# Will this change to a Trainium2 kernel pass its check?

The kernel runs 3 model parts in a row (nomic, lumina, bloom560) on the 8 cores of one Trainium2 chip. It is written with Tile and Bass and kept as a source tree under src/, which a build step joins into one file. The check builds it, runs it in the instruction-level simulator with the race detector on, and compares the outputs with a reference. The source before the change passes.

## The change

~~~diff
--- a/src/bloom/cache.py
+++ b/src/bloom/cache.py
@@ -1,23 +1,23 @@
 from src.common.lanes import Load
-def load_keys(k):
-    load(k, "k_past", "b_keys")
 def load_values(k):
-    load(k, "v_past", "b_vv")
-def load(k, name, buf):
-    sem, src, dst = Load(k.tc, buf), k.ins["bloom560_" + name], k.at(buf)
+    sem, src, dst = Load(k.tc, "b_vv"), k.ins["bloom560_v_past"], k.at("b_vv")
     for b in range(0, 16, 2):
         to, ap = dst[:, b : b + 2].rearrange("p b h j e -> p (b h) (j e)"), src[b : b + 2].rearrange("b h (p j) e -> p (b h) (j e)", j=4)
-        k.t[buf] = sem.tick(k.nc.sync.dma_start(to, ap))
-def keys(k, seqs, bank, act_only=False):
-    nc, pe, src = k.nc, k.pe, k.at("b_keys")
-    for b in seqs:
+        k.t["b_vv"] = sem.tick(k.nc.sync.dma_start(to, ap))
+def keys(k, bank):
+    nc, pe = k.nc, k.pe
+    for b in range(16):
+        if b % 4 == 0:
+            unit = k.stream.take("b_k")
         at = bank + b % 2
         ps = k.bank(at).rearrange("p (j c) -> p j c", j=4)
-        pe.wait(k.free[at], k.t["b_keys"])
+        pe.wait(k.free[at])
         for j in range(4):
             for h in range(2):
-                inst = nc.tensor.matmul(ps[64 * h : 64 * h + 64, j, :], src[:, b, h, j, :], k.ident, start=True, stop=True)
+                inst = nc.tensor.matmul(ps[64 * h : 64 * h + 64, j, :], unit[:, b % 4 * 2 + h, 64 * j : 64 * j + 64], k.ident, start=True, stop=True)
         done = pe.tick(inst)
-        lane, copy = (k.dve, nc.vector.tensor_copy) if b % 2 and not act_only else (k.act, nc.scalar.copy)
+        if b % 4 == 3:
+            k.stream.release(unit, done)
+        lane, copy = (k.dve, nc.vector.tensor_copy) if b % 2 else (k.act, nc.scalar.copy)
         k.free[at] = lane.do([done], copy, k.at("b_kT")[:, b, :, :], ps)
 
--- a/src/bloom/plan.py
+++ b/src/bloom/plan.py
@@ -2,24 +2,22 @@
 from src.common.arena import pack
 from src.common.names import BF, F32
 from src.common.stream import matrix
-def persist(at, values):
-    return {
-        **pack(at, ("b_kT", (128, 16, 4, 128), BF)),
-        **pack(
-            values, ("b_vv", (128, 16, 2, 4, 64), BF), ("b_bias", (32, 512), F32), ("b_qbd", (128, 512), BF),
-            ("b_sel", (2, 32), BF), ("b_slope", (2, 1), BF), ("b_neg", (32, 1), F32), ("b_bv", (1, 128), BF),
-        ),
-    }
+def persist(at):
+    return pack(at, ("b_vv", (128, 16, 2, 4, 64), BF), ("b_kT", (128, 16, 4, 128), BF))
 def work(at):
     f = (128, KB, 16)
     return pack(
-        at, ("b_part0", f, BF), ("b_x16", f, BF), ("b_x", f, BF), ("b_c", f, F32), ("b_sq", f, BF), ("b_ln", (128, 16), F32), ("b_r", (128, 16), F32), ("b_t", f, F32),
+        at, ("b_bias", (32, 512), F32), ("b_qbd", (128, 512), BF), ("b_sel", (2, 32), BF), ("b_slope", (2, 1), BF), ("b_neg", (32, 1), F32), ("b_bv", (1, 128), BF),
+        ("b_part0", f, BF), ("b_x16", f, BF), ("b_x", f, BF), ("b_c", f, F32), ("b_sq", f, BF), ("b_ln", (128, 16), F32), ("b_r", (128, 16), F32), ("b_t", f, F32),
         ("b_hT", f, BF), ("b_hT2", (128, KB, 16, 2), BF), ("b_kn", (128, 16), BF), ("b_vn", (32, 128), BF), ("b_sc", (32, 513), F32),
         ("b_pn", (32, 513), BF), ("b_negm", (32, 1), F32), ("b_sum", (32, 1), F32), ("b_rec", (32, 1), F32), ("b_last", (32, 1), F32), ("b_diag", (32, 32), BF),
         ("b_pT", (128, 4, 32), BF), ("b_half", (128, 16), F32), ("b_mix", (128, 16), BF), ("b_x1", f, F32), ("b_xb", f, BF),
         ("b_pre", (128, 4, 16), F32), ("b_cube", (128, 4, 16), F32), ("b_tanh", (128, 4, 16), F32), ("b_hid", (128, 4, 16), BF), ("b_part", (128, 128), BF),
         ("b_total", f, F32), ("b_yT", f, BF), ("b_y2", (16, 1024), BF),
     )
+def loads_keys(ins):
+    keys = ins["bloom560_k_past"]
+    return [("b_k", (128, 8, 256), [((0, 0), keys[b : b + 4].rearrange("b h (p j) e -> p (b h) (j e)", j=4))]) for b in range(0, 16, 4)]
 def loads(ins):
     i = lambda n: ins["bloom560_" + n]
     qk = ("b_qk", (128, 8, 256), [(0, i("w_q")), (128, i("w_k"))])
--- a/src/common/attn.py
+++ b/src/common/attn.py
@@ -1,10 +1,10 @@
 from src.common.names import EXP, MAX, MUL, X
 from src.common.warm import warm
 class Attention:
-    def __init__(self, k, prefix, items, kt, finish=None):
-        self.items, self.finish = items, finish
+    def __init__(self, k, prefix, items, kt, mix, finish):
+        self.items, self.mix, self.finish = items, mix, finish
         self.nc, self.k, self.l, self.kt = k.nc, k, k, kt
-        self.b = {n: k.at(n) for n in ("qT", "kT", "v")} | {"mix": k.at(f"{prefix}_mix")}
+        self.b = {n: k.at(n) for n in ("qT", "kT", "v")}
         for n in ("part", "negm", "recip", f"{prefix}_pT"):
             self.b[n[-2:] if n[-2:] == "pT" else n] = [k.at(f"{n}{i}") for i in range(2)]
         self.bank, self.free = k.bank, k.free
@@ -64,11 +64,9 @@
         dve.wait(done)
         got = dve.tick(self.nc.vector.reciprocal(recip[:, 0:n], out[:, :, 64]))
         dve.wait(got)
-        mix = self.b["mix"][:, t0:t1, h * 64 : h * 64 + 64]
-        self.mixed = self.free[bank] = dve.tick(self.nc.vector.tensor_tensor(mix, out[:, :, 0:64], recip[:, 0:n].unsqueeze(2).to_broadcast([128, n, 64]), MUL))
-        if self.finish and h == self.items[-1][0]:
-            yield
-            self.finish(t0, t1, self.mixed)
+        mixed = self.free[bank] = dve.tick(self.nc.vector.tensor_tensor(self.mix(h, t0, t1), out[:, :, 0:64], recip[:, 0:n].unsqueeze(2).to_broadcast([128, n, 64]), MUL))
+        yield
+        self.finish(self.items[i], mixed)
     def run(self, ready):
         n, pe = len(self.items), self.l.pe
         pe.wait(*ready)
--- a/src/common/exchange.py
+++ b/src/common/exchange.py
@@ -8,7 +8,7 @@
 FIRST = ("to core 0", None)
 GROUPS = (
     {"mod": ("l_mod", GATHER), "n_mix": ("n_recv", SCATTER), "z": ("l_zs", GATHER), "y0": ("y0_rows", FIRST)},
-    {"l_mix": ("l_recv", SCATTER), "x16": ("b_x16s", GATHER), **{f"h2_{q}": (f"l_h2_{q}", GATHER) for q in range(5)},
+    {"mixA": ("l_recvA", SCATTER), "mixB": ("l_recvB", SCATTER), "x16": ("b_x16s", GATHER), **{f"h2_{q}": (f"l_h2_{q}", GATHER) for q in range(5)},
      "b_part0": ("b_px", GATHER), **{f"sum{q}": (f"l_sum{q}", SCATTER) for q in range(2)}},
     {"b_mix": ("b_every", GATHER), "b_parts": ("b_parts", GATHER), **{f"sum{q}": (f"l_sum{q}", SCATTER) for q in range(2, 5)},
      **{f"y1_{q}": (f"y1_rows{q}", FIRST) for q in range(5)}},
--- a/src/common/plan.py
+++ b/src/common/plan.py
@@ -4,8 +4,8 @@
 from src.lumina import plan as lumina
 from src.lumina.config import KB, PARTS
 from src.nomic import plan as nomic
-SLOTS, KEPT, ONCE = 28, range(10, 21), range(4)
-BEHIND_KEYS, BEHIND_SCORES, BEHIND_H2 = range(28, 29), range(29, 33), range(33, 34)
+SLOTS, KEPT, ONCE, TURNED = 28, range(10, 21), range(4), range(4, 8)
+BEHIND_OPROJ, BEHIND_SCORES, BEHIND_H2 = range(28, 29), range(29, 33), range(33, 34)
 def whole():
     const = pack(0, ("ident", (128, 128), BF), ("ones", (128, 128), BF), ("rows", (128, 128), BF), ("table", (128, 128), F32), ("eps", (128, 3), F32))
     kept = lumina.persist(end(const))
@@ -14,7 +14,7 @@
     over = pack(end(kept), ("l_sum0", received[0], BF), ("l_sum4", received[4], BF), ("l_rows0", (PARTS[0][1], 1536), BF))
     recv1 = pack(end(folded), ("l_zs", (128, 8, 768), BF), ("n_recv", (96, 8, 160), BF))
     recv2 = pack(
-        end(folded), *((n, (128, 8, 128), BF) for n in ("b_x16s", "b_px", "b_parts")), ("b_every", (128, 8, 16), BF), ("l_mix", (128, 8, 192), BF),
+        end(folded), *((n, (128, 8, 128), BF) for n in ("b_x16s", "b_px", "b_parts")), ("b_every", (128, 8, 16), BF), ("l_mixA", (128, 8, 128), BF), ("l_mixB", (128, 8, 64), BF),
         *((f"l_rows{q}", (PARTS[q][1], 1536), BF) for q in (2, 3)),
     )
     heads = pack(
@@ -25,20 +25,20 @@
     first = nomic.work(end(heads))
     tabs = lumina.tables(end(first))
     second = lumina.work(heads["qT"].at, end(heads))
-    low = bloom.persist(end(second), ring["ring0"].at)
-    third = {**bloom.work(end(low))}
-    sum1 = pack(end(third), ("l_sum1", received[1], BF))
-    h = pack(ring[f"ring{KEPT.stop}"].at, ("l_recv", (128, 8, 192), BF), *((f"l_h2_{q}", shape, BF) for q, shape in received.items()))
+    low = bloom.persist(ring["ring0"].at)
+    third = bloom.work(end(second))
+    sum1 = pack(end(low), ("l_sum1", received[1], BF))
+    h = pack(ring[f"ring{KEPT.stop}"].at, ("l_recvA", (128, 8, 128), BF), ("l_recvB", (128, 8, 64), BF), *((f"l_h2_{q}", shape, BF) for q, shape in received.items()))
     late_slots = {
         f"ring{i}": Buffer(at + 4096 * j, [128, 2048], BF)
-        for at, slots in ((second["b_keys"].end - 4096, BEHIND_KEYS), (low["b_kT"].at, BEHIND_SCORES), (h["l_h2_2"].at, BEHIND_H2))
+        for at, slots in ((second["l_part1"].end, BEHIND_OPROJ), (low["b_kT"].at, BEHIND_SCORES), (h["l_h2_2"].at, BEHIND_H2))
         for j, i in enumerate(slots)
     }
-    assert second["l_part1"].end <= late_slots["ring28"].at and low["b_kT"].end >= late_slots["ring32"].end
-    assert low["b_vv"].end == ring[f"ring{ONCE.stop - 1}"].end
+    assert late_slots["ring28"].end <= end(second) and end(third) <= ring["ring0"].at
+    assert low["b_vv"].end == ring[f"ring{ONCE.stop - 1}"].end and low["b_kT"].end == ring[f"ring{TURNED.stop - 1}"].end == late_slots["ring32"].end
     n_w = {"n_w": Buffer(folded["l_w"].at, [128, 3, 6, 192], BF)}
-    rows = {f"l_rows{q}": Buffer({**over, **recv2}[n].at, [PARTS[q][1], 1536], BF) for q, n in ((1, "l_mix"), (4, "l_rows0"))}
-    late = {f"l_sum{q}": Buffer(h[n].at, list(received[q]), BF) for q, n in ((2, "l_h2_1"), (3, "l_recv"))}
+    rows = {f"l_rows{q}": Buffer({**over, **recv2}[n].at, [PARTS[q][1], 1536], BF) for q, n in ((1, "l_mixA"), (4, "l_rows0"))}
+    late = {f"l_sum{q}": Buffer(h[n].at, list(received[q]), BF) for q, n in ((2, "l_h2_1"), (3, "l_recvA"))}
     assert late["l_sum3"].end <= h["l_h2_1"].at and late["l_sum2"].end <= h["l_h2_2"].at
     assert end(over) <= end(folded) and end(tabs) <= ring["ring0"].at and end(h) <= SLAB
     assert end(sum1) <= ring[f"ring{KEPT.start}"].at, f"{end(sum1)} past slot {KEPT.start} at {ring[f'ring{KEPT.start}'].at}"
@@ -49,5 +49,5 @@
 def loads(ins):
     n_o, n_ffn = nomic.loads(ins)
     l_qkv, l_o, l_ffn = lumina.loads(ins)
-    return lumina.loads_mod(ins) + n_o + n_ffn[:18] + l_qkv + n_ffn[18:], l_o + l_ffn + bloom.loads(ins)
+    return lumina.loads_mod(ins) + n_o + n_ffn[:18] + l_qkv + n_ffn[18:] + bloom.loads_keys(ins), l_o + l_ffn + bloom.loads(ins), "b_k"
 
--- a/src/common/stream.py
+++ b/src/common/stream.py
@@ -16,8 +16,8 @@
         self.held = None
         self.issued = self.taken = 0
         self.ready, self.slot = {}, {}
-    def add(self, early, late):
-        self.loads, self.late = early + late, len(early)
+    def add(self, early, late, apart):
+        self.loads, self.late, self.apart = early + late, len(early), apart
     def hold(self, name):
         self.held = next(i for i, load in enumerate(self.loads) if load[0] == name)
     def go(self, name, *tickets):
@@ -40,7 +40,9 @@
         end = len(self.loads) if self.held is None else self.held
         while self.issued < min(most, end):
             i = self.issued
-            if i < self.late:
+            if self.loads[i][0] == self.apart:
+                slots = [s for s in self.free if s[0] in self.kept]
+            elif i < self.late:
                 slots = list(self.free)
             elif self.once:
                 slots = [s for s in self.free if s[0] in self.once]
@@ -55,9 +57,11 @@
             lane.wait(ticket)
             view = self._view(i)
             _, shape, pieces = self.loads[i]
-            for col, src in pieces:
-                dst, src = view[:, :, col : col + src.shape[1]], src.rearrange("(k p) c -> p k c", p=shape[0])
-                self.ready[i] = self.sems[self.slot[i]].tick(lane.engine.dma_start(dst, src))
+            for at, src in pieces:
+                if len(src.shape) == 2:
+                    at, src = (0, at), src.rearrange("(k p) c -> p k c", p=shape[0])
+                (p0, col), (p, _, c) = at, src.shape
+                self.ready[i] = self.sems[self.slot[i]].tick(lane.engine.dma_start(view[p0 : p0 + p, :, col : col + c], src))
             self.issued += 1
     def take(self, name, *lanes):
         i = self.taken
--- a/src/lumina/attend.py
+++ b/src/lumina/attend.py
@@ -1,5 +1,9 @@
 from src.common.attn import Attention
 from src.lumina.config import ITEMS, KT
 def run(k):
-    Attention(k, "l", ITEMS, KT).run([*k.t["heads"], k.t["zeroed"]])
+    first, last = k.at("l_mixA"), k.at("l_mixB")
+    mix = lambda h, t0, t1: first[:, t0:t1, 64 * h : 64 * h + 64] if h < 2 else last[:, t0:t1, :]
+    before = [i for i in ITEMS if i[0] < 2][-1]
+    finish = lambda item, mixed: k.section.finish(k.pool, [first], mixed) if item == before else None
+    Attention(k, "l", ITEMS, KT, mix, finish).run([*k.t["heads"], k.t["zeroed"]])
 
--- a/src/lumina/oproj.py
+++ b/src/lumina/oproj.py
@@ -1,42 +1,48 @@
-from src.bloom.cache import keys
-from src.common.linear import Weights, project
+from src.bloom import setup
+from src.common.linear import Weights
 from src.common.names import ADD, BF, MUL
 from src.common.norm import Norm
 from src.lumina.config import EPS, KB, OWN, PARTS
 from src.lumina.mod import mod
-def transpose_mix(k):
+FIRST = 8
+def turn(k, received, first, bank, lane):
     nc, pe = k.nc, k.pe
-    flat = k.at("l_recv")[:].rearrange("p r e -> p (r e)")
-    k.t["l_mT"] = {}
-    for g in range(3):
-        ps = k.bank(g, BF)[:, 0:512]
-        pe.wait(k.free[g])
-        for i in range(4):
-            b = 4 * g + i
-            inst = nc.tensor.transpose(ps[:, i * 128 : i * 128 + 128], flat[:, b * 128 : b * 128 + 128], k.ident)
-        done = pe.tick(inst)
-        lane, copy = (k.act, nc.scalar.copy) if g == 1 else (k.dve, nc.vector.tensor_copy)
-        lane.wait(done)
-        k.free[g] = k.t["l_mT"][g] = lane.tick(copy(k.at("l_mT")[:, 4 * g : 4 * g + 4, :].rearrange("p b c -> p (b c)"), ps))
+    flat, ps = received[:].rearrange("p r e -> p (r e)"), k.bank(bank, BF)[:, 0:512]
+    offset = 0 if first < FIRST else 128 * FIRST
+    pe.wait(k.free[bank])
+    for i in range(4):
+        col = 128 * (first + i) - offset
+        inst = nc.tensor.transpose(ps[:, i * 128 : i * 128 + 128], flat[:, col : col + 128], k.ident)
+    copy = nc.scalar.copy if lane is k.act else nc.vector.tensor_copy
+    k.free[bank] = lane.do([pe.tick(inst)], copy, k.at("l_mT")[:, first : first + 4, :].rearrange("p b c -> p (b c)"), ps)
+    return k.free[bank]
+def products(k, w, o, blocks):
+    out = k.bank(o % 3)[:, 128 * (o // 3) : 128 * (o // 3) + 128]
+    for b in blocks:
+        inst = k.nc.tensor.matmul(out, w.at(b, 128 * (o % 4)), k.at("l_mT")[:, b, :], start=o < 3 and b == 0, stop=b == KB - 1, skip_group_check=True)
+    return inst, out
 def run(k):
     nc, pe, act, dve = k.nc, k.pe, k.act, k.dve
-    keys(k, range(8), 2)
-    transpose_mix(k)
-    x, xT, xb, mT = k.at("l_res"), k.at("l_xT"), k.at("l_xb"), k.at("l_mT")
-    w, gate = Weights(k, "l_o", 3, 4, 512), mod(k, 2)
+    x, xT, xb = k.at("l_res"), k.at("l_xT"), k.at("l_xb")
+    chunks, gate = [Weights(k, "l_o", 3, 4, 512) for _ in range(3)], mod(k, 2)
     norm = Norm(k, x, k.at("l_c"), k.at("l_sq"), k.at("l_ln")[:], k.at("l_r")[:], KB, OWN, 3, EPS, (6, 7))
-    pe.wait(*k.t["l_mT"].values())
+    pe.wait(turn(k, k.at("l_recvA"), 0, 3, dve), turn(k, k.at("l_recvA"), 4, 4, act), *(k.free[b] for b in range(3)))
     for o in range(KB):
         if o % 4 == 0:
-            w.take()
-        b = o % 2
+            chunks[o // 4].take()
+        products(k, chunks[o // 4], o, range(FIRST))
+    setup.run(k, 7)
+    pe.wait(turn(k, k.at("l_recvB"), FIRST, 5, dve))
+    for o in range(KB):
+        b, w = o % 3, chunks[o // 4]
         pe.wait(k.free[b])
-        done = pe.tick(project(k, k.bank(b)[:, 0:OWN], w, o % 4 * 128, lambda i: mT[:, i, :], KB))
+        inst, product = products(k, w, o, range(FIRST, KB))
+        done = pe.tick(inst)
         if o % 4 == 3:
             w.release(done)
         if o:
             norm.add(o - 1, xb[:, o - 1, :], cast)
-        add = lambda out: dve.do([done], nc.vector.scalar_tensor_tensor, out, k.bank(b)[:, 0:OWN], gate[:, o : o + 1], xT[:, o % 6, :], MUL, ADD)
+        add = lambda out: dve.do([done], nc.vector.scalar_tensor_tensor, out, product, gate[:, o : o + 1], xT[:, o % 6, :], MUL, ADD)
         if o == KB - 1:
             cast = add(xb[:, o, :])
         ready = k.free[b] = add(x[:, o, :])
--- a/src/lumina/plan.py
+++ b/src/lumina/plan.py
@@ -1,7 +1,7 @@
 from src.common.arena import pack
 from src.common.names import BF, F32
 from src.common.stream import matrix
-from src.lumina.config import KB, KT, MOST, OWN, PARTS
+from src.lumina.config import D, KB, KT, MOST, OWN, PARTS
 def persist(at):
     return pack(
         at, ("l_cond", (128, 2, 12), F32), ("l_c12", (128, 12), BF), ("l_own", (128, 9), F32), ("l_mod", (128, 8, 9), F32), ("l_scale", (128, 2, 12), F32),
@@ -18,14 +18,14 @@
             ("raw", (128, 6, 64), BF), ("ra", (128, 6, 64), BF), ("rb", (128, 6, 64), BF), ("rot", (128, 6, 64), BF),
             ("sqh", (128, 6, 64), BF), ("ss", (128, 6), F32), ("lnh", (128, 6), F32), ("rs", (128, 6), F32))),
     )
-    attn = pack(at, ("l_pT0", (128, KT, 512), BF), ("l_pT1", (128, KT, 512), BF), ("b_keys", (128, 16, 2, 4, 64), BF))
+    attn = pack(at, ("l_pT0", (128, KT, 512), BF), ("l_pT1", (128, KT, 512), BF), ("l_space", (128, 8192), BF))
     tail = pack(
         heads, ("l_res", (128, KB, OWN), F32), *((f"l_h{q}", (128, KB, n), BF) for q, (_, n) in enumerate(PARTS)), ("l_c", (128, KB, OWN), F32),
         *((f"l_{n}{i}", (128, 256), F32) for i in range(2) for n in ("tanh", "silu")), *((f"l_hid{i}", (128, 4, 256), BF) for i in range(2)),
     )
     over = {**pack(tail["l_tanh0"].at, ("l_mT", (128, KB, OWN), BF), ("l_sq", (128, KB, OWN), BF)), **pack(tail["l_h0"].at, ("l_xb", (128, KB, OWN), BF))}
-    assert tail["l_hid1"].end <= attn["b_keys"].at and tail["l_res"].end <= at
-    down = pack(attn["b_keys"].at, *((f"l_part{i}", (128, 8 * KB * MOST), BF) for i in range(2)))
+    assert tail["l_hid1"].end <= attn["l_space"].at and tail["l_res"].end <= at
+    down = pack(attn["l_space"].at, *((f"l_part{i}", (128, 8 * KB * MOST), BF) for i in range(2)))
     last = pack(tail["l_c"].at, *((f"l_{n}{i}", (128, KB, MOST), t) for n, t in (("y", F32), ("yT", BF)) for i in range(2)))
     sums = pack(tail["l_hid1"].end, ("l_s", (128, 4, KB * MOST), F32))
     return {**front, **attn, **tail, **over, **down, **last, **sums}
@@ -38,5 +38,13 @@
         rows = slice(u * 384, u * 384 + 384)
         qkv.append(("l_qkv", (128, 3, 576), [(192 * i, ins[f"lumina_w_{n}"][rows, :]) for i, n in enumerate("kqv")]))
     ffn = [unit for n in ("gate", "up", "down") for unit in matrix(f"l_{n}", ins[f"lumina_w_{n}"], 4, 512)]
-    return qkv, matrix("l_o", ins["lumina_w_o"], 4, 512), ffn
+    return qkv, loads_o(ins["lumina_w_o"]), ffn
+def loads_o(w):
+    out = []
+    for c in range(0, D, 512):
+        for u in range(2):
+            out.append(("l_o", (128, 4, 512), [((0, 0), w[768 * u : 768 * u + 768, c : c + 512].rearrange("(k q) c -> q k c", q=192)[0:128])]))
+        pairs = w[:, c : c + 512].rearrange("(m two q) c -> two q m c", two=2, q=192)
+        out.append(("l_o", (128, 4, 512), [((64 * two, 0), pairs[two, 128:192]) for two in range(2)]))
+    return out
 
--- a/src/nomic/attend.py
+++ b/src/nomic/attend.py
@@ -1,9 +1,10 @@
 from src.common.attn import Attention
 from src.common.names import BF
-from src.nomic.config import ITEMS, KT
+from src.nomic.config import HEADS, ITEMS, KT
 def run(k):
-    finish = lambda t0, t1, ready: pack(k, range(t0, t1), ready)
-    Attention(k, "n", ITEMS, KT, finish).run([*k.t["heads"], k.t["ones"], k.t["zeroed"]])
+    mix = lambda h, t0, t1: k.at("n_mix")[:, t0:t1, 64 * h : 64 * h + 64]
+    finish = lambda item, mixed: pack(k, range(*item[1:]), mixed) if item[0] == HEADS - 1 else None
+    Attention(k, "n", ITEMS, KT, mix, finish).run([*k.t["heads"], k.t["ones"], k.t["zeroed"]])
 def pack(k, tiles, ready):
     nc, pe, dve = k.nc, k.pe, k.dve
     send = k.at("n_send")[:].rearrange("p s (u j) -> p u s j", u=2)
--- a/src/schedule.py
+++ b/src/schedule.py
@@ -6,7 +6,7 @@
 from src.common.core import Core
 from src.common.exchange import Exchange
 from src.common.names import BF
-from src.common.plan import BEHIND_H2, BEHIND_KEYS, BEHIND_SCORES, loads, whole
+from src.common.plan import BEHIND_H2, BEHIND_OPROJ, BEHIND_SCORES, loads, whole
 from src.common.section import section
 from src.common.warm import warm
 from src.lumina import attend as l_attend
@@ -46,21 +46,20 @@
     with section(k, "nomic_rows"):
         fold.split_bias(k)
         output.run(k)
-        warm(k, 5, 12)
+        cache.keys(k, 0)
     store_own_y0(k)
 def lumina(k, ex):
     with section(k, "lumina_qkv"):
         l_qkv.run(k, lambda: k.stream.go("b_qk", k.pe.now))
     ex.send_to_first("y0", k.at("n_y0")[:].rearrange("p h c -> p (h c)"), lambda: store_y0(k, ex))
     ex.next_group()
-    with section(k, "lumina_attention"):
+    with section(k, "lumina_attention", k.dve):
         setup.load(k)
         setup.constants(k)
-        cache.load_keys(k)
         l_attend.run(k)
-    ex.send("l_mix", k.at("l_mix")[:])
+    ex.send("mixA", k.at("l_mixA")[:])
+    ex.send("mixB", k.at("l_mixB")[:])
     with section(k, "lumina_oproj"):
-        setup.run(k, 1)
         l_oproj.run(k)
     for q in range(len(PARTS)):
         with section(k, f"lumina_h{q}"):
@@ -68,11 +67,10 @@
         if q < 2:
             send_h(k, ex, q)
     ex.send("x16", k.at("b_x16")[:].rearrange("p b t -> p (b t)"))
-    with section(k, "bloom_keys"):
+    with section(k, "lumina_wait"):
         k.nc.scalar.preload_act_table_set(k.EXP_TANH)
-        cache.keys(k, range(8, 16), 2, act_only=True)
-        k.stream.open(BEHIND_KEYS, k.pe.now)
-        warm(k, 4, 4)
+        k.stream.open(BEHIND_OPROJ, k.pe.now)
+        warm(k, 4, 16)
 def send_h(k, ex, q):
     ex.send(f"h2_{q}", k.at(f"l_h{q}")[:].rearrange("p b j -> p (b j)"))
 def after(n, side):
~~~

## Review

The diff rebuilds the layout in src/common/plan.py: b_kT moves into ring slots, b_vv stays on ring0 onwards, and l_mix splits into l_mixA and l_mixB. Which offsets do the ring, the persistent tiles and the late slots take, and which asserts guard them?

~~~text
$ cat -n src/common/plan.py | sed -n '1,60p'
1	from src.bloom import plan as bloom
2	from src.common.arena import SLAB, Buffer, end, pack
3	from src.common.names import BF, F32
4	from src.lumina import plan as lumina
5	from src.lumina.config import KB, PARTS
6	from src.nomic import plan as nomic
7	SLOTS, KEPT, ONCE = 28, range(10, 21), range(4)
8	BEHIND_KEYS, BEHIND_SCORES, BEHIND_H2 = range(28, 29), range(29, 33), range(33, 34)
9	def whole():
10	    const = pack(0, ("ident", (128, 128), BF), ("ones", (128, 128), BF), ("rows", (128, 128), BF), ("table", (128, 128), F32), ("eps", (128, 3), F32))
11	    kept = lumina.persist(end(const))
12	    folded = lumina.folded(end(kept))
13	    received = {q: (128, 8, KB * n) for q, (_, n) in enumerate(PARTS)}
14	    over = pack(end(kept), ("l_sum0", received[0], BF), ("l_sum4", received[4], BF), ("l_rows0", (PARTS[0][1], 1536), BF))
15	    recv1 = pack(end(folded), ("l_zs", (128, 8, 768), BF), ("n_recv", (96, 8, 160), BF))
16	    recv2 = pack(
17	        end(folded), *((n, (128, 8, 128), BF) for n in ("b_x16s", "b_px", "b_parts")), ("b_every", (128, 8, 16), BF), ("l_mix", (128, 8, 192), BF),
18	        *((f"l_rows{q}", (PARTS[q][1], 1536), BF) for q in (2, 3)),
19	    )
20	    heads = pack(
21	        max(end(recv1), end(recv2)), ("qT", (128, 3, 1024), BF), ("kT", (128, 3, 1280), BF), ("v", (128, 10, 3, 65), BF),
22	        *((f"{n}{i}", s, t) for i in range(2) for n, s, t in (("part", (128, 4, 3), F32), ("negm", (128, 4), BF), ("recip", (128, 4), F32))),
23	    )
24	    ring = pack(SLAB - SLOTS * 4096, *((f"ring{i}", (128, 2048), BF) for i in range(SLOTS)))
25	    first = nomic.work(end(heads))
26	    tabs = lumina.tables(end(first))
27	    second = lumina.work(heads["qT"].at, end(heads))
28	    low = bloom.persist(end(second), ring["ring0"].at)
29	    third = {**bloom.work(end(low))}
30	    sum1 = pack(end(third), ("l_sum1", received[1], BF))
31	    h = pack(ring[f"ring{KEPT.stop}"].at, ("l_recv", (128, 8, 192), BF), *((f"l_h2_{q}", shape, BF) for q, shape in received.items()))
32	    late_slots = {
33	        f"ring{i}": Buffer(at + 4096 * j, [128, 2048], BF)
34	        for at, slots in ((second["b_keys"].end - 4096, BEHIND_KEYS), (low["b_kT"].at, BEHIND_SCORES), (h["l_h2_2"].at, BEHIND_H2))
35	        for j, i in enumerate(slots)
36	    }
37	    assert second["l_part1"].end <= late_slots["ring28"].at and low["b_kT"].end >= late_slots["ring32"].end
38	    assert low["b_vv"].end == ring[f"ring{ONCE.stop - 1}"].end
39	    n_w = {"n_w": Buffer(folded["l_w"].at, [128, 3, 6, 192], BF)}
40	    rows = {f"l_rows{q}": Buffer({**over, **recv2}[n].at, [PARTS[q][1], 1536], BF) for q, n in ((1, "l_mix"), (4, "l_rows0"))}
41	    late = {f"l_sum{q}": Buffer(h[n].at, list(received[q]), BF) for q, n in ((2, "l_h2_1"), (3, "l_recv"))}
42	    assert late["l_sum3"].end <= h["l_h2_1"].at and late["l_sum2"].end <= h["l_h2_2"].at
43	    assert end(over) <= end(folded) and end(tabs) <= ring["ring0"].at and end(h) <= SLAB
44	    assert end(sum1) <= ring[f"ring{KEPT.start}"].at, f"{end(sum1)} past slot {KEPT.start} at {ring[f'ring{KEPT.start}'].at}"
45	    parts = [const, kept, folded, over, recv1, recv2, heads, first, tabs, second, low, third, sum1, ring, h, late, late_slots, n_w, rows]
46	    out = {name: b for part in parts for name, b in part.items()}
47	    assert sum(map(len, parts)) == len(out), "two buffers of one name"
48	    return out
49	def loads(ins):
50	    n_o, n_ffn = nomic.loads(ins)
51	    l_qkv, l_o, l_ffn = lumina.loads(ins)
52	    return lumina.loads_mod(ins) + n_o + n_ffn[:18] + l_qkv + n_ffn[18:], l_o + l_ffn + bloom.loads(ins)
~~~

The diff restricts the b_k loads to kept slots and places b_vv and b_kT on ring slots 0 to 7. How does src/common/arena.py define the arena packing, line by line?

~~~text
$ grep -rnE . src/common/arena.py
1:from src.common.names import BF, F32
2:SLAB = 212_736
3:BYTES = {BF: 2, F32: 4}
4:class Buffer:
5:    def __init__(self, at, shape, dtype):
6:        self.at, self.shape, self.dtype = at, shape, dtype
7:        n = BYTES[dtype]
8:        for s in shape[1:]:
9:            n *= s
10:        self.end = at + (n + 31) // 32 * 32
11:def pack(at, *rows):
12:    out = {}
13:    for name, shape, dtype in rows:
14:        out[name] = Buffer(at, list(shape), dtype)
15:        at = out[name].end
16:    assert at <= SLAB, f"{name} ends at {at}"
17:    return out
18:def end(plan):
19:    return max(b.end for b in plan.values())
20:class Arena:
21:    def __init__(self, nc, base, plan):
22:        self.nc, self.base, self.plan = nc, base, plan
23:        self.tensors = {}
24:        self.psum = [nc.alloc_psum_tensor(f"banks{i}", [128, 1024], F32) for i in range(0, 8, 2)]
25:        self.bank_free = [None] * 8
26:    def at(self, name):
27:        if name not in self.tensors:
28:            b = self.plan[name]
29:            self.tensors[name] = self.nc.alloc_sbuf_tensor_at(name, b.shape, b.dtype, offset=self.base + b.at)
30:        return self.tensors[name]
31:    def bank(self, i, dtype=F32, n=1):
32:        ap = self.psum[i // 2][:, i % 2 * 512 : (i % 2 + n) * 512]
33:        return ap if dtype == F32 else ap.bitcast(dtype)
~~~

The diff changes Stream.add, the slot choice and the piece loop in src/common/stream.py. How are free slots ordered, released, opened and held, and which ticket does a unit wait for?

~~~text
$ cat -n src/common/stream.py | sed -n '1,80p'
1	from src.common.lanes import Load
2	class Unit:
3	    def __init__(self, stream, number):
4	        self.stream, self.number = stream, number
5	    def __getitem__(self, key):
6	        return self.stream._view(self.number)[key]
7	    @property
8	    def ready(self):
9	        return self.stream.ready[self.number]
10	class Stream:
11	    def __init__(self, k, slots, kept, once):
12	        self.k, self.slots, self.kept, self.once = k, slots, kept, list(once)
13	        self.loads, self.late = [], None
14	        self.sems = {i: Load(k.tc, f"slot{i}") for i in range(slots)}
15	        self.free = [(i, None) for i in range(slots)]
16	        self.held = None
17	        self.issued = self.taken = 0
18	        self.ready, self.slot = {}, {}
19	    def add(self, early, late):
20	        self.loads, self.late = early + late, len(early)
21	    def hold(self, name):
22	        self.held = next(i for i, load in enumerate(self.loads) if load[0] == name)
23	    def go(self, name, *tickets):
24	        self.held = None
25	        if name:
26	            self.hold(name)
27	        self.k.sp.wait(*tickets)
28	        self.feed()
29	    def open(self, slots, ticket):
30	        for i in slots:
31	            self.sems[i] = Load(self.k.tc, f"slot{i}")
32	            self.free.append((i, ticket))
33	        self.feed()
34	    def _view(self, i):
35	        p, kc, c = self.loads[i][1]
36	        return self.k.at(f"ring{self.slot[i]}")[0:p, 0 : kc * c].rearrange("p (k c) -> p k c", k=kc)
37	    def feed(self, most=1000, lane=None):
38	        lane = lane or self.k.sp
39	        most += self.issued
40	        end = len(self.loads) if self.held is None else self.held
41	        while self.issued < min(most, end):
42	            i = self.issued
43	            if i < self.late:
44	                slots = list(self.free)
45	            elif self.once:
46	                slots = [s for s in self.free if s[0] in self.once]
47	            else:
48	                slots = [s for s in self.free if s[0] in self.kept or s[0] >= self.slots]
49	            if not slots:
50	                return
51	            if i >= self.late and self.once:
52	                self.once.remove(slots[0][0])
53	            self.free.remove(slots[0])
54	            self.slot[i], ticket = slots[0]
55	            lane.wait(ticket)
56	            view = self._view(i)
57	            _, shape, pieces = self.loads[i]
58	            for col, src in pieces:
59	                dst, src = view[:, :, col : col + src.shape[1]], src.rearrange("(k p) c -> p k c", p=shape[0])
60	                self.ready[i] = self.sems[self.slot[i]].tick(lane.engine.dma_start(dst, src))
61	            self.issued += 1
62	    def take(self, name, *lanes):
63	        i = self.taken
64	        assert self.loads[i][0] == name and i in self.ready, f"load {i} is {self.loads[i][0]}, not {name}, or not issued"
65	        self.taken += 1
66	        for lane in lanes or (self.k.pe,):
67	            if lane:
68	                lane.wait(self.ready[i])
69	        return Unit(self, i)
70	    def release(self, unit, ticket):
71	        slot = self.slot[unit.number]
72	        if unit.number < self.late or slot in self.kept:
73	            self.free.append((slot, ticket))
74	        self.feed()
75	def matrix(name, w, kc, cc, p=128):
76	    ku, cu = w.shape[0] // (kc * p), w.shape[1] // cc
77	    return [(name, (p, kc, cc), [(0, w[u * kc * p : (u + 1) * kc * p, c * cc : (c + 1) * cc])]) for c in range(cu) for u in range(ku)]
~~~

The diff moves keys to nomic_rows, gives lumina_attention an extra engine argument and renames the section bloom_keys to lumina_wait. In which order does src/schedule.py run the sections and the opens up to bloom_keys?

~~~text
$ cat -n src/schedule.py | sed -n '1,80p'
1	from src.bloom import attend as b_attend
2	from src.bloom import cache, final, setup
3	from src.bloom import ffn as b_ffn
4	from src.common import consts, heads
5	from src.common.arena import SLAB
6	from src.common.core import Core
7	from src.common.exchange import Exchange
8	from src.common.names import BF
9	from src.common.plan import BEHIND_H2, BEHIND_KEYS, BEHIND_SCORES, loads, whole
10	from src.common.section import section
11	from src.common.warm import warm
12	from src.lumina import attend as l_attend
13	from src.lumina import ffn as l_ffn
14	from src.lumina import fold, mod, z
15	from src.lumina import inputs as l_inputs
16	from src.lumina import oproj as l_oproj
17	from src.lumina import qkv as l_qkv
18	from src.lumina.config import PARTS
19	from src.nomic import attend, ffn, inputs, oproj, output, qkv
20	def nomic(k, ex):
21	    with section(k, "nomic_attention"):
22	        inputs.load_weights(k)
23	        inputs.load(k)
24	        consts.fill(k)
25	        consts.load(k)
26	        heads.fill(k)
27	        fold.fill(k)
28	        k.stream.feed()
29	        l_inputs.load(k)
30	        warm(k, 7, 10)
31	        qkv.run(k, lambda: mod.silu(k, 6), lambda: consts.table(k, 4))
32	        attend.run(k)
33	    ex.send("n_mix", k.at("n_send")[:])
34	    with section(k, "modulation"):
35	        mod.product(k, 5)
36	    ex.send("mod", k.at("l_own")[:])
37	    with section(k, "nomic_tail"):
38	        k.nc.scalar.preload_act_table_set(k.EXP_LN)
39	        heads.clear_max(k)
40	        l_inputs.tables(k)
41	        warm(k, 7, 2)
42	        oproj.run(k)
43	        ffn.run(k)
44	        z.run(k)
45	    ex.send("z", k.at("l_z")[:].rearrange("p b c -> p (b c)"))
46	    with section(k, "nomic_rows"):
47	        fold.split_bias(k)
48	        output.run(k)
49	        warm(k, 5, 12)
50	    store_own_y0(k)
51	def lumina(k, ex):
52	    with section(k, "lumina_qkv"):
53	        l_qkv.run(k, lambda: k.stream.go("b_qk", k.pe.now))
54	    ex.send_to_first("y0", k.at("n_y0")[:].rearrange("p h c -> p (h c)"), lambda: store_y0(k, ex))
55	    ex.next_group()
56	    with section(k, "lumina_attention"):
57	        setup.load(k)
58	        setup.constants(k)
59	        cache.load_keys(k)
60	        l_attend.run(k)
61	    ex.send("l_mix", k.at("l_mix")[:])
62	    with section(k, "lumina_oproj"):
63	        setup.run(k, 1)
64	        l_oproj.run(k)
65	    for q in range(len(PARTS)):
66	        with section(k, f"lumina_h{q}"):
67	            l_oproj.part(k, q)
68	        if q < 2:
69	            send_h(k, ex, q)
70	    ex.send("x16", k.at("b_x16")[:].rearrange("p b t -> p (b t)"))
71	    with section(k, "bloom_keys"):
72	        k.nc.scalar.preload_act_table_set(k.EXP_TANH)
73	        cache.keys(k, range(8, 16), 2, act_only=True)
74	        k.stream.open(BEHIND_KEYS, k.pe.now)
75	        warm(k, 4, 4)
76	def send_h(k, ex, q):
77	    ex.send(f"h2_{q}", k.at(f"l_h{q}")[:].rearrange("p b j -> p (b j)"))
78	def after(n, side):
79	    for _ in range(n):
80	        yield
~~~

ring0 to ring3 carry b_vv and ring4 to ring7 carry b_kT under the change, and the stream gives free slots in list order. Which code holds, feeds, takes and releases units, and so decides who is in slots 4 to 7 when keys writes b_kT?

~~~text
$ grep -rnE 'stream\.|\.take\(|\.release\(|stream = |Stream\(|hold\(|Weights\(|matrix\(' src
src/bloom/plan.py:26:    return [qk, ("b_v", (128, 8, 128), [(0, i("w_v"))])] + matrix("b_o", i("w_o"), 8, 256) + matrix("b_up", i("w_up"), 8, 256) + matrix("b_down", i("w_down"), 4, 512)
src/bloom/ffn.py:10:        w = Weights(k, name, 1, nk, per * 128)
src/bloom/ffn.py:11:        w.take()
src/bloom/ffn.py:17:        w.release(done)
src/bloom/attend.py:7:    qk, wv = k.stream.take("b_qk"), k.stream.take("b_v")
src/bloom/attend.py:14:    k.stream.release(qk, done)
src/bloom/attend.py:26:    k.stream.release(wv, done)
src/schedule.py:28:        k.stream.feed()
src/schedule.py:53:        l_qkv.run(k, lambda: k.stream.go("b_qk", k.pe.now))
src/schedule.py:74:        k.stream.open(BEHIND_KEYS, k.pe.now)
src/schedule.py:87:    k.stream.go("b_o", k.pe.now)
src/schedule.py:89:    k.stream.go(None)
src/schedule.py:95:        l_ffn.take(k)
src/schedule.py:102:    bloom = after(5, b_attend.steps(k, lambda scored: k.stream.open(BEHIND_SCORES, scored)))
src/schedule.py:108:    ffn_part(k, 2, bloom, after(6, l_ffn.rows(k, 1)), behind=lambda: k.stream.open(BEHIND_H2, k.pe.now), drain=bloom, sent="b_mix")
src/schedule.py:172:        k.stream.add(*loads(ins))
src/schedule.py:173:        k.stream.hold("l_o")
src/common/core.py:17:        self.stream = Stream(self, SLOTS, KEPT, ONCE)
src/common/stream.py:6:        return self.stream._view(self.number)[key]
src/common/stream.py:9:        return self.stream.ready[self.number]
src/common/stream.py:21:    def hold(self, name):
src/common/stream.py:26:            self.hold(name)
src/common/stream.py:75:def matrix(name, w, kc, cc, p=128):
src/common/swiglu.py:20:                    weights.take()
src/common/swiglu.py:28:                    weights.release(k.pe.tick(inst))
src/common/linear.py:6:        self.units = [self.k.stream.take(self.name) for _ in range(self.ku)]
src/common/linear.py:11:            self.k.stream.release(unit, ticket)
src/nomic/plan.py:23:            ffn += matrix(f"n_{n}", ins[f"nomic_w_{n}"][:, c * 1024 : c * 1024 + 1024], 2, 1024)
src/nomic/plan.py:24:    return matrix("n_o", ins["nomic_w_o"], 8, 256, 96), ffn + matrix("n_down", ins["nomic_w_down"], 8, 256)
src/nomic/ffn.py:11:    ffn = SwiGLU(k, "n", xb, k.t["n_xb"], Weights(k, "n_gate", 3, 2, 1024), Weights(k, "n_up", 3, 2, 1024), KB, FB, OWN, GROUP)
src/nomic/ffn.py:16:    fold.take(k)
src/nomic/ffn.py:17:    w = Weights(k, "n_down", 3, 8, 256)
src/nomic/ffn.py:23:            w.take()
src/nomic/ffn.py:28:            w.release(done)
src/nomic/oproj.py:9:    w = Weights(k, "n_o", 1, 8, 256)
src/nomic/oproj.py:14:            w.take()
src/nomic/oproj.py:19:            w.release(done)
src/lumina/plan.py:40:    ffn = [unit for n in ("gate", "up", "down") for unit in matrix(f"l_{n}", ins[f"lumina_w_{n}"], 4, 512)]
src/lumina/plan.py:41:    return qkv, matrix("l_o", ins["lumina_w_o"], 4, 512), ffn
src/lumina/mod.py:15:        units = [k.stream.take("l_wmod") for _ in range(3)]
(48 lines in all)
~~~

The schedule lines showed keys leaves a section after lumina_h4 for nomic_rows, and they did not show the later part. In src/schedule.py, where do load_values and the late opens come?

~~~text
$ cat -n src/schedule.py | sed -n '80,159p'
80	        yield
81	    yield from side
82	def once(n, call):
83	    for _ in range(n):
84	        yield
85	    call()
86	def load_rest(k):
87	    k.stream.go("b_o", k.pe.now)
88	    cache.load_values(k)
89	    k.stream.go(None)
90	def both(*sides):
91	    while [side for side in sides if next(side, side) is not side]:
92	        yield
93	def lumina_ffn_and_bloom(k, ex):
94	    with section(k, "lumina_ffn0", k.act):
95	        l_ffn.take(k)
96	        l_ffn.hidden(k, 0, once(1, lambda: load_rest(k)))
97	        l_ffn.down(k, 0, iter(()))
98	        k.section.finish(k.pool, [k.at("b_part0")], k.dve.now)
99	    ex.send("b_part0", k.at("b_part0")[:].rearrange("p b t -> p (b t)"))
100	    ex.send("sum0", l_ffn.part(k, 0))
101	    send_h(k, ex, 2)
102	    bloom = after(5, b_attend.steps(k, lambda scored: k.stream.open(BEHIND_SCORES, scored)))
103	    ffn_part(k, 1, bloom, after(7, l_ffn.rows(k, 0)))
104	    ex.send("sum1", l_ffn.part(k, 1))
105	    send_h(k, ex, 3)
106	    send_h(k, ex, 4)
107	    ex.next_group()
108	    ffn_part(k, 2, bloom, after(6, l_ffn.rows(k, 1)), behind=lambda: k.stream.open(BEHIND_H2, k.pe.now), drain=bloom, sent="b_mix")
109	    ex.send("b_mix", k.at("b_mix")[:])
110	    ex.send("sum2", l_ffn.part(k, 2))
111	    send_y1(k, ex, 0)
112	    send_y1(k, ex, 1)
113	    bloom = after(5, b_ffn.steps(k))
114	    ffn_part(k, 3, bloom, after(7, l_ffn.rows(k, 2)))
115	    ex.send("sum3", l_ffn.part(k, 3))
116	    send_y1(k, ex, 2)
117	    ffn_part(k, 4, bloom)
118	    ex.send("sum4", l_ffn.part(k, 4))
119	    with section(k, "lumina_rows3", k.act):
120	        for _ in bloom:
121	            pass
122	        l_ffn.last_rows(k, 3)
123	    send_y1(k, ex, 3)
124	    ex.send("b_parts", k.at("b_part")[:])
125	    with section(k, "lumina_rows4"):
126	        warm(k, 6, 4)
127	        l_ffn.last_rows(k, 4)
128	    send_y1(k, ex, 4)
129	    with section(k, "bloom_final"):
130	        final.run(k)
131	    k.nc.scalar.dma_start(k.outs[2][:, :], k.at("b_y2")[:])
132	def ffn_part(k, q, bloom, rows=iter(()), behind=None, drain=iter(()), sent=None):
133	    with section(k, f"lumina_ffn{q}", k.act):
134	        side = both(bloom, rows)
135	        l_ffn.hidden(k, q, side)
136	        if behind:
137	            behind()
138	        l_ffn.down(k, q, side)
139	        for _ in both(rows, drain):
140	            pass
141	        if sent:
142	            k.section.finish(k.pool, [k.at(sent)], k.dve.now)
143	def pieces(q):
144	    t0, n = PARTS[q]
145	    for h in range(2):
146	        a, b = max(t0, 64 * h), min(t0 + n, 64 * h + 64)
147	        if a < b:
148	            yield h, a - 64 * h, slice(a - t0, b - t0)
149	def send_y1(k, ex, q):
150	    y1, mine = k.outs[1][:, :].rearrange("(h r j) c -> h r j c", h=2, r=8), k.at(f"l_rows{q}")
151	    others = ex.outs[f"y1_{q}"].rearrange("(r j) c -> r j c", r=8)[1:]
152	    place = lambda h, j, rows: y1[h, :, j : j + rows.stop - rows.start, :]
153	    for h, j, rows in pieces(q):
154	        k.nc.scalar.dma_start(place(h, j, rows)[0], mine[rows, :])
155	    ex.send_to_first(f"y1_{q}", mine[:], lambda: [k.nc.sync.dma_start(place(h, j, rows)[1:], others[:, rows, :]) for h, j, rows in pieces(q)])
156	def store_own_y0(k):
157	    out, y0 = k.outs[0], k.at("n_y0")
158	    for h in range(2):
159	        k.nc.scalar.dma_start(out[256 + 512 * h : 320 + 512 * h, :], y0[0:64, h, :])
~~~

src/lumina/plan.py replaces b_keys by l_space and l_o loads become row-permuted. What offsets do the lumina tiles have in the second plan?

~~~text
$ cat -n src/lumina/plan.py | sed -n '1,42p'
1	from src.common.arena import pack
2	from src.common.names import BF, F32
3	from src.common.stream import matrix
4	from src.lumina.config import KB, KT, MOST, OWN, PARTS
5	def persist(at):
6	    return pack(
7	        at, ("l_cond", (128, 2, 12), F32), ("l_c12", (128, 12), BF), ("l_own", (128, 9), F32), ("l_mod", (128, 8, 9), F32), ("l_scale", (128, 2, 12), F32),
8	        ("l_shift", (128, 12), BF), ("l_xT", (128, 6, OWN), BF), ("l_ln", (128, OWN), F32), ("l_r", (128, OWN), F32),
9	    )
10	def folded(at):
11	    return pack(at, ("l_w", (128, 6, 576), BF), ("l_wt", (128, 576), F32), ("l_bias", (128, 576), BF), ("l_ones", (128, 128), BF))
12	def tables(at):
13	    return pack(at, ("l_cos", (128, KT, 32), BF), ("l_sin", (128, KT, 32), BF), ("l_gain", (128, 2, 64), BF), ("l_tabs", (128, 2, 2, KT, 64), BF))
14	def work(heads, at):
15	    front = pack(
16	        at, ("l_c6", (128, 6, OWN), F32), ("l_sq6", (128, 6, OWN), BF), ("l_z", (128, 6, OWN), BF),
17	        *((f"l_{n}{i}", s, t) for i in range(2) for n, s, t in (
18	            ("raw", (128, 6, 64), BF), ("ra", (128, 6, 64), BF), ("rb", (128, 6, 64), BF), ("rot", (128, 6, 64), BF),
19	            ("sqh", (128, 6, 64), BF), ("ss", (128, 6), F32), ("lnh", (128, 6), F32), ("rs", (128, 6), F32))),
20	    )
21	    attn = pack(at, ("l_pT0", (128, KT, 512), BF), ("l_pT1", (128, KT, 512), BF), ("b_keys", (128, 16, 2, 4, 64), BF))
22	    tail = pack(
23	        heads, ("l_res", (128, KB, OWN), F32), *((f"l_h{q}", (128, KB, n), BF) for q, (_, n) in enumerate(PARTS)), ("l_c", (128, KB, OWN), F32),
24	        *((f"l_{n}{i}", (128, 256), F32) for i in range(2) for n in ("tanh", "silu")), *((f"l_hid{i}", (128, 4, 256), BF) for i in range(2)),
25	    )
26	    over = {**pack(tail["l_tanh0"].at, ("l_mT", (128, KB, OWN), BF), ("l_sq", (128, KB, OWN), BF)), **pack(tail["l_h0"].at, ("l_xb", (128, KB, OWN), BF))}
27	    assert tail["l_hid1"].end <= attn["b_keys"].at and tail["l_res"].end <= at
28	    down = pack(attn["b_keys"].at, *((f"l_part{i}", (128, 8 * KB * MOST), BF) for i in range(2)))
29	    last = pack(tail["l_c"].at, *((f"l_{n}{i}", (128, KB, MOST), t) for n, t in (("y", F32), ("yT", BF)) for i in range(2)))
30	    sums = pack(tail["l_hid1"].end, ("l_s", (128, 4, KB * MOST), F32))
31	    return {**front, **attn, **tail, **over, **down, **last, **sums}
32	def loads_mod(ins):
33	    w = ins["lumina_w_mod"]
34	    return [("l_wmod", (128, 4, 384), [(0, w[u * 512 : u * 512 + 512, c * 384 : c * 384 + 384])]) for c in range(3) for u in range(3)]
35	def loads(ins):
36	    qkv = []
37	    for u in range(4):
38	        rows = slice(u * 384, u * 384 + 384)
39	        qkv.append(("l_qkv", (128, 3, 576), [(192 * i, ins[f"lumina_w_{n}"][rows, :]) for i, n in enumerate("kqv")]))
40	    ffn = [unit for n in ("gate", "up", "down") for unit in matrix(f"l_{n}", ins[f"lumina_w_{n}"], 4, 512)]
41	    return qkv, matrix("l_o", ins["lumina_w_o"], 4, 512), ffn
~~~

The looks showed the late opens, that load_values, which loads b_vv, follows go("b_o"), and that sharing is by offset in src/common/plan.py. The grep was cut at 40 of 48 lines, so the l_qkv take and release are not shown. How does section, called with k.dve in the diff, order tiles, banks and finish(pool, tiles, ticket)?

~~~text
$ cat -n src/common/section.py | sed -n '1,80p'
1	from contextlib import contextmanager
2	class Section:
3	    def __init__(self, k):
4	        self.k, self.done, self.listed, self.counts = k, {}, set(), {}
5	    def mark(self, lane, tensors):
6	        if lane.name not in self.k.marks:
7	            self.k.marks[lane.name] = self.k.tc.alloc_semaphore(f"mark_{lane.name}")
8	        sem = self.k.marks[lane.name]
9	        self.counts[sem] = self.counts.get(sem, 0) + 1
10	        lane.engine.nop().then_inc(sem, 1)
11	        self.done[sem, self.counts[sem]] = [t[:] for t in tensors]
12	        self.listed |= {t.name for t in tensors}
13	    def finish(self, lane, tensors, *tickets):
14	        lane.wait(*tickets)
15	        self.mark(lane, tensors)
16	@contextmanager
17	def section(k, name, by=None):
18	    k.section, lane = s, by = Section(k), by or k.pool
19	    with k.tc.tile_critical(name=name, done=s.done):
20	        yield
21	        lane.wait(k.pe.now, k.act.now, k.dve.now, k.pool.now)
22	        aps = (getattr(x, "bass_ap", None) for inst in k.nc.cur_bb.bb.instructions for x in (*inst.ins, *inst.outs))
23	        used = {ap.tensor.name for ap in aps if ap is not None} - s.listed
24	        s.mark(lane, [t for t in (*k.arena.tensors.values(), *k.arena.psum) if t.name in used])
~~~

The diff uses banks 0 to 2 as four column groups each, 3 to 5 for turn, 7 for setup, and 0 and 1 for keys in nomic_rows. Who else takes which bank, and who writes k.free in src?

~~~text
$ grep -rnE '(k|self|l)\.(bank|free)\b.*[(\[]|^ITEMS|^PARTS|^MOST|^OWN|^KB|HEADS =|banks' src
src/bloom/first.py:8:    total = k.bank(0)[:, 0:128]
src/bloom/first.py:9:    k.pe.wait(k.free[0])
src/bloom/first.py:13:    k.free[0] = done = dve.do([k.pe.tick(inst)], nc.vector.tensor_tensor, k.at("b_t")[:], total.rearrange("p (b t) -> p b t", b=KB), gate, MUL)
src/bloom/config.py:17:KB = D // 128
src/bloom/final.py:5:    total, ps = k.at("b_total"), k.bank(0)[:, 0:128]
src/bloom/final.py:6:    pe.wait(k.free[0])
src/bloom/final.py:11:    ps = k.bank(0, BF)[0:16, 0:1024]
src/bloom/final.py:15:    k.free[0] = dve.do([pe.tick(inst)], nc.vector.tensor_copy, k.at("b_y2")[:], ps)
src/bloom/setup.py:16:    ps = k.bank(bank)[0:32, 0:1]
src/bloom/setup.py:17:    done = pe.do([picked, k.t["b_small"], k.free[bank]], nc.tensor.matmul, ps, sel[:], k.at("b_slope")[:], start=True, stop=True)
src/bloom/setup.py:18:    k.free[bank] = done = dve.do([done], nc.vector.tensor_scalar, neg[:], ps, -1.0, None, MUL)
src/bloom/ffn.py:6:    ps = k.bank(bank)[:, 0 : nb * 16].rearrange("p (b t) -> p b t", b=nb)
src/bloom/ffn.py:7:    k.pe.wait(k.free[bank], *ready)
src/bloom/ffn.py:26:    k.free[0] = done = dve.do([done], nc.vector.tensor_tensor, x1[:], y, k.at("b_x")[:], ADD)
src/bloom/ffn.py:37:    k.free[1] = done = dve.do([done], nc.vector.tensor_tensor, pre, u, k.vec("bloom560_b_up").unsqueeze(2).to_broadcast([128, 4, 16]), ADD)
src/bloom/ffn.py:50:    k.free[0] = k.dve.do([done], k.nc.vector.tensor_copy, k.at("b_part")[:].rearrange("p (b t) -> p b t", b=KB), y)
src/bloom/cache.py:15:        ps = k.bank(at).rearrange("p (j c) -> p j c", j=4)
src/bloom/cache.py:16:        pe.wait(k.free[at], k.t["b_keys"])
src/bloom/cache.py:22:        k.free[at] = lane.do([done], copy, k.at("b_kT")[:, b, :, :], ps)
src/bloom/attend.py:8:    acc = k.bank(0)[:, 0:32].rearrange("p (n t) -> p n t", n=2)
src/bloom/attend.py:9:    pe.wait(hT, k.free[0])
src/bloom/attend.py:19:    k.t["b_q"] = k.free[0] = dve.do([], nc.vector.tensor_scalar, k.at("b_kn")[:], acc[:, 1, :], k.vec("bloom560_b_k"), None, ADD)
src/bloom/attend.py:21:    acc = k.bank(1)[0:32, 0:128]
src/bloom/attend.py:22:    pe.do([k.free[1], k.t["b_small"], wide], nc.tensor.matmul, acc, k.ones[0:1, 0:32], k.at("b_bv")[:], start=True, stop=False)
src/bloom/attend.py:28:    k.t["b_vn"] = k.free[1] = act.do([done], nc.scalar.copy, k.at("b_vn")[:], acc)
src/bloom/attend.py:31:    s, sn = k.bank(2)[0:32, :], k.bank(0)[0:32, 0:1]
src/bloom/attend.py:32:    pe.wait(k.t["b_q"], k.free[2], k.free[0])
src/bloom/attend.py:44:    k.free[2] = k.free[0] = done = dve.do([], nc.vector.tensor_scalar, sc[:, 512:513], sn, 0.125, None, MUL)
src/bloom/attend.py:56:    tp = k.bank(0, BF)[:, 0:128].rearrange("p (j r) -> p j r", j=4)
src/bloom/attend.py:57:    pe.wait(k.t["b_pn"], k.free[0])
src/bloom/attend.py:60:    k.free[0] = turned = act.do([pe.tick(inst)], nc.scalar.copy, pT[:], tp)
src/bloom/attend.py:64:    o = k.bank(1)[:, 0:64].rearrange("p (b c) -> p b c", b=16)
src/bloom/attend.py:65:    pe.do([diag, k.t["b_vn"], k.free[1]], nc.tensor.matmul, o[:, :, 0::3], k.at("b_vn")[:], k.at("b_diag")[:].rearrange("p (b h) -> p b h", h=2), start=True, stop=False, skip_group_check=True)
src/bloom/attend.py:79:        k.free[1] = dve.do([moved], nc.vector.tensor_tensor, k.at("b_mix")[rows, :], o[rows, :, 2 * h + h], half[rows, :], ADD)
src/common/norm.py:3:    def __init__(self, k, x, c, sq, ln, r, nb, width, group, eps, banks):
src/common/norm.py:6:        self.banks = banks
src/common/norm.py:7:        self.sum, self.var = (k.bank(b)[:, 0:width] for b in banks)
src/common/norm.py:10:        k.pe.wait(ticket, k.free[self.banks[0]] if b == 0 else None)
src/common/norm.py:21:        k.free[self.banks[0]] = self.centered[b]
src/common/norm.py:24:        k.pe.wait(self.squared[b], k.free[self.banks[1]] if b == 0 else None)
(145 lines in all)
~~~

section marks tensors by name after waiting for four engines, and finish marks early and removes them from the last mark; the bank grep was cut at 40 of 145 lines. In src/common/attn.py, does moving the yield and the finish call keep order of items and all mixes of heads below 2 before the mark?

~~~text
$ cat -n src/common/attn.py | sed -n '1,80p'
1	from src.common.names import EXP, MAX, MUL, X
2	from src.common.warm import warm
3	class Attention:
4	    def __init__(self, k, prefix, items, kt, finish=None):
5	        self.items, self.finish = items, finish
6	        self.nc, self.k, self.l, self.kt = k.nc, k, k, kt
7	        self.b = {n: k.at(n) for n in ("qT", "kT", "v")} | {"mix": k.at(f"{prefix}_mix")}
8	        for n in ("part", "negm", "recip", f"{prefix}_pT"):
9	            self.b[n[-2:] if n[-2:] == "pT" else n] = [k.at(f"{n}{i}") for i in range(2)]
10	        self.bank, self.free = k.bank, k.free
11	        self.s_turn = self.t_turn = 0
12	        self.maxed, self.exped, self.pt_free, self.negm_free = {}, {}, {}, {}
13	    def score_steps(self, i):
14	        h, t0, t1 = self.items[i]
15	        pe, dve = self.l.pe, self.l.dve
16	        nk = self.kt * 128
17	        part, negm = self.b["part"][i % 2], self.b["negm"][i % 2]
18	        chunks = [(c, min(512, nk - c)) for c in range(0, nk, 512)]
19	        for t in range(t0, t1):
20	            for j, (c, w) in enumerate(chunks):
21	                bank = self.s_turn % 3
22	                self.s_turn += 1
23	                pe.wait(self.free[bank])
24	                done = pe.tick(self.nc.tensor.matmul(self.bank(bank)[:, 0:w], self.b["qT"][:, h, t * 128 : t * 128 + 128], self.b["kT"][:, h, c : c + w], start=True, stop=True))
25	                dve.wait(done)
26	                self.free[bank] = dve.tick(self.nc.vector.tensor_reduce(part[:, t - t0, j : j + 1], self.bank(bank)[:, 0:w], X, MAX))
27	                yield
28	        dve.wait(dve.now, self.negm_free.get(i % 2))
29	        self.maxed[i] = dve.tick(self.nc.vector.tensor_reduce(negm[:, 0 : t1 - t0], part[:, 0 : t1 - t0, 0 : len(chunks)], X, MAX, negate=True))
30	    def max_rows(self, i):
31	        h, t0, t1 = self.items[i]
32	        pe, act = self.l.pe, self.l.act
33	        bank = 3 + self.t_turn % 3
34	        self.t_turn += 1
35	        pe.wait(self.free[bank], self.maxed[i])
36	        for t in range(t0, t1):
37	            done = pe.tick(self.nc.tensor.matmul(self.bank(bank)[64:65, (t - t0) * 128 : (t - t0) * 128 + 128], self.b["negm"][i % 2][:, t - t0 : t - t0 + 1], self.k.ident, start=True, stop=True))
38	        self.negm_free[i % 2] = done
39	        act.wait(done)
40	        self.free[bank] = self.rows = act.tick(self.nc.scalar.copy(self.b["qT"][64:65, h, t0 * 128 : t1 * 128], self.bank(bank)[64:65, 0 : (t1 - t0) * 128]))
41	    def exp_step(self, i, b):
42	        h, t0, t1 = self.items[i]
43	        pe, act = self.l.pe, self.l.act
44	        w = (t1 - t0) * 128
45	        bank = 3 + self.t_turn % 3
46	        self.t_turn += 1
47	        pe.wait(self.free[bank])
48	        done = pe.tick(self.nc.tensor.matmul(self.bank(bank)[:, 0:w], self.b["kT"][:, h, b * 128 : b * 128 + 128], self.b["qT"][:, h, t0 * 128 : t1 * 128], start=True, stop=True))
49	        act.wait(done, self.pt_free.get(i % 2) if b == 0 else None)
50	        self.exped[i] = self.free[bank] = act.tick(self.nc.scalar.activation(self.b["pT"][i % 2][:, b, 0:w], self.bank(bank)[:, 0:w], EXP, scale=0.125))
51	    def value_steps(self, i):
52	        h, t0, t1 = self.items[i]
53	        pe, dve, n = self.l.pe, self.l.dve, t1 - t0
54	        bank = 6 + i % 2
55	        out = self.bank(bank)[:, 0 : n * 65].rearrange("p (t e) -> p t e", t=n)
56	        pe.wait(self.free[bank], self.exped[i])
57	        for t in range(n):
58	            for b in range(self.kt):
59	                inst = self.nc.tensor.matmul(out[:, t, :], self.b["pT"][i % 2][:, b, t * 128 : t * 128 + 128], self.b["v"][:, b, h, :], start=b == 0, stop=b == self.kt - 1)
60	            if t == n - 1:
61	                self.pt_free[i % 2] = done = pe.tick(inst)
62	            yield
63	        recip = self.b["recip"][i % 2]
64	        dve.wait(done)
65	        got = dve.tick(self.nc.vector.reciprocal(recip[:, 0:n], out[:, :, 64]))
66	        dve.wait(got)
67	        mix = self.b["mix"][:, t0:t1, h * 64 : h * 64 + 64]
68	        self.mixed = self.free[bank] = dve.tick(self.nc.vector.tensor_tensor(mix, out[:, :, 0:64], recip[:, 0:n].unsqueeze(2).to_broadcast([128, n, 64]), MUL))
69	        if self.finish and h == self.items[-1][0]:
70	            yield
71	            self.finish(t0, t1, self.mixed)
72	    def run(self, ready):
73	        n, pe = len(self.items), self.l.pe
74	        pe.wait(*ready)
75	        for _ in self.score_steps(0):
76	            warm(self.k, 5, 1)
77	        scores = self.begin_scores(1)
78	        self.max_rows(0)
79	        for i in range(n):
80	            values = self.value_steps(i - 1) if i else iter(())
~~~

The open question on l_qkv remains: src/nomic/ffn.py:16 calls fold.take before the n_down units are taken. In src/lumina/fold.py, which engine reads the l_qkv units and when are they released, since keys now writes b_kT over slots 4 to 7?

~~~text
$ cat -n src/lumina/fold.py | sed -n '1,75p'
1	from src.common.names import ADD, MUL, SUB
2	from src.lumina.mod import mod
3	def fill(k):
4	    pool, nc = k.pool, k.nc
5	    for name in ("l_ones", "l_bias"):
6	        pool.do([pool.now], nc.gpsimd.memset, k.at(name)[:], 0.0)
7	    for row in (0, 32):
8	        k.t["l_ones"] = pool.do([pool.now], nc.gpsimd.memset, k.at("l_ones")[row : row + 1, :], 1.0)
9	def take(k):
10	    nc, dve = k.nc, k.dve
11	    for i, j in enumerate((1, 4)):
12	        dve.do([], nc.vector.tensor_scalar, k.at("l_scale")[:, i, :], mod(k, j), 1.0, None, ADD)
13	    k.t["l_shift"] = dve.do([], nc.vector.tensor_copy, k.at("l_shift")[:], mod(k, 0))
14	    k.t["l_units"] = [k.stream.take("l_qkv", dve, k.pe) for _ in range(4)]
15	def block(k, b):
16	    return k.t["l_units"][b // 3][:, b % 3, :]
17	def fold(k, b):
18	    nc, dve, s, t, out = k.nc, k.dve, k.at("l_scale")[:, 0, :], k.at("l_wt"), k.at("l_w")[:, b, :]
19	    hi = dve.do([k.t["l_shift"], k.t.get("l_w")], nc.vector.tensor_scalar, t[:], block(k, 6 + b), s[:, 6 + b : 7 + b], None, MUL)
20	    lo, scale = block(k, b), s[:, b : b + 1]
21	    for two in range(2):
22	        to, low, high = halves(out[:, 0:384], "two i"), halves(lo[:, 0:384], "i two"), halves(t[:, 0:384], "i two")
23	        dve.do([hi], nc.vector.scalar_tensor_tensor, to[:, :, two, :], low[:, :, two, :], scale, high[:, :, two, :], MUL, ADD)
24	    k.t["l_w"] = dve.do([], nc.vector.scalar_tensor_tensor, out[:, 384:576], lo[:, 384:576], scale, t[:, 384:576], MUL, ADD)
25	def halves(ap, order):
26	    return ap.rearrange(f"p (h {order}) -> p h two i", two=2, i=32)
27	HALVES = ((0, 384), (384, 576))
28	def bias(k, n):
29	    nc, pe, (c0, c1) = k.nc, k.pe, HALVES[n]
30	    pe.wait(k.t["l_shift"], k.free[6 + n])
31	    for b in range(12):
32	        inst = nc.tensor.matmul(k.bank(6 + n)[0:1, 0 : c1 - c0], k.at("l_shift")[:, b : b + 1], block(k, b)[:, c0:c1], start=b == 0, stop=b == 11)
33	    k.t["l_bias"] = pe.tick(inst)
34	def split_bias(k):
35	    nc, act, dve, done = k.nc, k.act, k.dve, k.t["l_bias"]
36	    for unit in k.t["l_units"]:
37	        k.stream.release(unit, done)
38	    for n, (c0, c1) in enumerate(HALVES):
39	        ps = k.bank(6 + n)[0:1, 0 : c1 - c0]
40	        high, low = (k.at("l_bias")[r : r + 1, c0:c1] for r in (0, 32))
41	        if n == 0:
42	            ps, high, low = halves(ps, "i two"), halves(high, "two i"), halves(low, "two i")
43	        done_high = act.do([done, k.t["l_ones"]], nc.scalar.copy, high, ps)
44	        k.free[6 + n] = k.t["l_bias"] = dve.do([done_high], nc.vector.tensor_tensor, low, ps, high, SUB)
~~~

l_qkv units are released in split_bias on the PE bias ticket, before output.run; value_steps now yields before finish for every item, where before it did so only with a finish and for the last head. The tail of Attention.run is not shown. Still open is products in oproj: start=True comes for o below 3 alone, yet each bank holds four column groups. What do docs say start does to a whole bank?

~~~text
$ grep -rnE 'start=|start_flag|zero region|pending|2 ?KB|accumulat' docs
(library or docs, not printed)
~~~

docs/trainium-docs/engines/06-advanced-details.md:153-155 says that a start clears the written bits of the whole 2 KiB bank in the written quadrants, and later products overwrite cleared columns. That supports four groups per bank. The tail of Attention.run, output.run, core.py and the semaphore budget stay unread. Does the check agree with a pass?

## Verdict

1. The change feeds Bloom keys through the ring, writes b_kT in nomic_rows, splits l_mix and starts Lumina's output products with half A.
2. b_kT takes 16384 bytes, ring4 to ring7, after b_vv on ring0 to ring3. Late loads use slots 0 to 3 once, kept slots 10 to 20, or opened ones (stream.py:43-48). l_qkv units are read by PE and DVE (fold.py:19-32); split_bias releases them before keys. Section marks likely order those reads before b_kT.
3. b_k is restricted to kept slots and lies behind the other early loads; l_o is held. The release tickets precede its DMA. A missing issue is unlikely.
4. l_o rows match the halves: eight blocks of 128 rows from 192, then four pairs of 64. A rank's 192 columns split the same way.
5. Banks 0 to 2 hold four groups each, with one start per bank. The clear covers the bank and later columns overwrite, so sums hold. The second pass waits k.free[b] per product; turns use banks 3 to 5, setup 7, norm 6 and 7.
6. finish marks l_mixA after the last item of heads 0 and 1; DVE order covers earlier mixes. The section's last mark excludes listed tensors (section.py:23).
7. Open: the tail of Attention.run with one more yield, placement asserts that depend on unread KT and MOST, and Tile's overlap rules. The risk that weighs most is step 2; it likely comes out ordered.

Forecast: passes.

## The check

~~~text
tile_stack_nomic_lumina_bloom560.py: 45 modules, 1760 lines
Relative error of output 0 in the simulator: 3.199e-03
Relative error of output 1 in the simulator: 3.838e-03
Relative error of output 2 in the simulator: 6.006e-03
1 passed
~~~

## What the pass rests on

The check passed with relative errors 3.199e-03, 3.838e-03 and 6.006e-03, which agrees with the forecast. The start rule in products of src/lumina/oproj.py keeps half A sums alive across two passes. Does one start per column group, rather than per bank, lose them?

In products of src/lumina/oproj.py, start is true at b == 0 and o < 3 alone, once for each of banks 0 to 2. The documented start clears the written bits of a whole bank in the quadrants it writes, here all of them. With a start for each o, the starts of o 3, 6 and 9 clear the bits of the groups before them in the bank. The second pass then overwrites the half A sums of o 0 to 8 and adds only to o 9 to 11, so the attention projection should be wrong, with no wait changed.

~~~diff
--- a/src/lumina/oproj.py
+++ b/src/lumina/oproj.py
@@ -19,7 +19,7 @@
 def products(k, w, o, blocks):
     out = k.bank(o % 3)[:, 128 * (o // 3) : 128 * (o // 3) + 128]
     for b in blocks:
-        inst = k.nc.tensor.matmul(out, w.at(b, 128 * (o % 4)), k.at("l_mT")[:, b, :], start=o < 3 and b == 0, stop=b == KB - 1, skip_group_check=True)
+        inst = k.nc.tensor.matmul(out, w.at(b, 128 * (o % 4)), k.at("l_mT")[:, b, :], start=b == 0, stop=b == KB - 1, skip_group_check=True)
     return inst, out
 def run(k):
     nc, pe, act, dve = k.nc, k.pe, k.act, k.dve
~~~

Likely wrong values: the build and the race detector should stay silent, output 0 should keep 3.199e-03, and output 1 should fail the comparison with a much larger relative error because half A is lost for o 0 to 8.

~~~text
tile_stack_nomic_lumina_bloom560.py: 45 modules, 1760 lines
Relative error of output 0 in the simulator: 3.199e-03
Relative error of output 1 in the simulator: 1.518e-01
Relative error of output 2 in the simulator: 1.969e-01
E   AssertionError: relative error 1.517596e-01 > 2e-2 in output 1
E   assert 0.15175958768062342 < 0.02
1 failed
~~~

## Why

In src/lumina/oproj.py, products keeps four column groups in each of banks 0 to 2, adding half A in a first pass and half B in a second. The change sets start once per bank, at b == 0 for o below 3; it passed with 3.838e-03 on output 1. With start at b == 0 for every o, later starts fell in banks whose earlier groups still awaited half B: output 1 rose to 1.518e-01 and failed, while output 0 stayed at 3.199e-03. The runs do not isolate the placement of b_kT on ring4 to ring7, the kept slots for b_k, or the early mark of l_mixA. In Lumina's output projection, results held where no start fell in a bank between the first and last product of a group there, and failed where one did.

Read before the verdict: src/common/plan.py:1-60, src/common/stream.py:1-80, src/schedule.py:1-80, src/schedule.py:80-159, src/lumina/plan.py:1-42, src/common/section.py:1-80, src/common/attn.py:1-80, src/lumina/fold.py:1-75.
